# Will this change to a Trainium2 kernel pass its check?

The kernel runs 3 model parts in a row (unet, rnnt, qwen05) on the 8 cores of one Trainium2 chip. It is written with Tile and Bass and kept as a source tree under src/, which a build step joins into one file. The check builds it, runs it in the instruction-level simulator with the race detector on, and compares the outputs with a reference. The source before the change passes.

## The change

~~~diff
--- a/src/common/attend.py
+++ b/src/common/attend.py
@@ -18,7 +18,26 @@
     def fillers(bank, count):
         for _ in range(count):
             nc.tensor.matmul(bank, lhsT=k.c.ident[:], rhs=fill[0][:, 0:512], start=True, stop=True)
+    def shape(n):
+        it, ps, rows = items[n], scores[n % len(scores)], items[n].q.shape[1]
+        return it, ps, rows, it.shape, soft[0:rows, n, :], ps[0:rows, 0 : it.shape[0], 0 : it.shape[1]]
+    def score(n):
+        it, ps, rows, (_, width), _, _ = shape(n)
+        for x, (b, first, keys) in enumerate(it.keys):
+            more = it.masked and x == len(it.keys) - 1
+            mm = nc.tensor.matmul(ps[0:rows, b, first : first + keys.shape[1]], lhsT=it.q, rhs=keys, start=True, stop=not more)
+        if it.masked:
+            mm = nc.tensor.matmul(ps[:, 0, width - 128 : width], lhsT=k.c.ident[:], rhs=mask, start=False, stop=True)
+        scored[n] = s.pe.up(mm)
+    ahead = min(total, len(scores))
+    score(0)
     for step in range(total + lag + 1):
+        n = step
+        if n < total:
+            _, _, _, _, w, view = shape(n)
+            s.dve.wait(s.pe, scored[n])
+            peaks[n] = s.dve.up(nc.vector.tensor_reduce(out=w[:, 0:1], in_=view, axis=AX.XY, op=ALU.max, negate=True))
+        beside(s, step, False)
         n = step - lag
         if 0 <= n < total:
             it, bank, rows = items[n], banks(turns[n % 2]), items[n].q.shape[1]
@@ -36,26 +55,19 @@
             copied[n] = line, line.up(copy(pt[n % 2][:, 0 : tiles * rows], turn.view(bank, 128, tiles * rows)))
             if fill:
                 fillers(scores[n % len(scores)][:, 0, :], fill[1])
+            if n + ahead < total:
+                score(n + ahead)
         n = step
         if n < total:
-            it, ps, rows = items[n], scores[n % len(scores)], items[n].q.shape[1]
-            (count, width), w = it.shape, soft[0:rows, n, :]
-            view = ps[0:rows, 0:count, 0:width]
-            for x, (b, first, keys) in enumerate(it.keys):
-                more = it.masked and x == len(it.keys) - 1
-                mm = nc.tensor.matmul(ps[0:rows, b, first : first + keys.shape[1]], lhsT=it.q, rhs=keys, start=True, stop=not more)
-            if it.masked:
-                mm = nc.tensor.matmul(ps[:, 0, width - 128 : width], lhsT=k.c.ident[:], rhs=mask, start=False, stop=True)
-            scored[n] = s.pe.up(mm)
-            s.dve.wait(s.pe, scored[n])
-            peaks[n] = s.dve.up(nc.vector.tensor_reduce(out=w[:, 0:1], in_=view, axis=AX.XY, op=ALU.max, negate=True))
-            beside(s, step, False)
+            _, _, rows, (count, width), w, view = shape(n)
             s.act.wait(s.dve, peaks[n])
             if n >= len(p):
                 s.act.wait(s.pe, turned[n - len(p)])
             out = p[n % len(p)][0:rows, 0 : width * count].rearrange("p (b c) -> p b c", c=width)
             exps[n] = s.act.up(nc.scalar.activation(out=out, in_=view, func=ACTF.Exp, bias=w[:, 0:1], scale=1.0, accum_out=w[:, 1:2]))
         beside(s, step, True)
+        if step + 1 < ahead:
+            score(step + 1)
         n = step - lag - 1
         if n >= 0:
             it, rows = items[n], items[n].q.shape[1]
--- a/src/common/stream.py
+++ b/src/common/stream.py
@@ -1,7 +1,7 @@
 from typing import NamedTuple
 from src.common.arena import BYTES
 RING = 4
-PIECE = 340_000
+PIECE = 250_000
 class Load(NamedTuple):
     tensor: object
     out: object
--- a/src/qwen05/config.py
+++ b/src/qwen05/config.py
@@ -9,9 +9,9 @@
 HID = 608
 HT = ((0, 128), (128, 128), (256, 128), (384, 128), (512, 96))
 EPS = 1e-6
-FILL = 10
-STEP_FILL = (1, 3)
-WARM = (3, 6, 2, 0)
+FILL = 6
+STEP_FILL = (1, 2)
+WARM = (0, 6, 2, 0)
 ROW, MIX, PART, LANES = 0, 1, 2, 4
 OUT = 8
 FIRST = 640
--- a/src/qwen05/heads.py
+++ b/src/qwen05/heads.py
@@ -33,7 +33,7 @@
                 norm.step(s, steps[step, late])
         scores = [k.arena.pairs[x][:, b : b + 1, :] for x in (0, 3) for b in range(2)]
         fill = (self.w.v[:].rearrange("p t c -> p (t c)"), *cf.STEP_FILL)
-        done = attend.run(k, s, self.items(), p.p, p.pt, h.soft, p.mask[:], scores, (4, 5), (2, 0), 0, 4, lambda n: n > 1, fill, beside)
+        done = attend.run(k, s, self.items(), p.p, p.pt, h.soft, p.mask[:], scores, (4, 5), (2, 0), 0, 3, lambda n: n > 1, fill, beside)
         for t in range(2):
             s.finished(s.dve, done[3 - 2 * t], h.mix[t])
     def send(self):
--- a/src/qwen05/tables.py
+++ b/src/qwen05/tables.py
@@ -26,14 +26,14 @@
         for i in (0, 2):
             s.dve.up(v.tensor_scalar_mul(p.cols[:, i : i + 1], p.cols[:, i : i + 1], 0.125))
 def angles(k, p):
-    nc, v, psum = k.nc, k.nc.vector, k.arena.over(5, 6)
+    nc, v, psum = k.nc, k.nc.vector, k.arena.over(6)
     dve = [*p.angles, *p.angles4, p.cos, p.sin, *psum]
     with order.section(k, pe=[k.c.ident, *p.angles4, *psum], dve=dve) as s:
         for n, (src, wide, out, signs) in enumerate(((p.angles[0], p.angles4[0], p.cos, (1, 1)), (p.angles[1], p.angles4[1], p.sin, (-1, 1)))):
             for b in range(4):
                 count = s.dve.up(v.tensor_scalar_mul(wide[:, :, b, :], src[:], float(signs[b % 2])))
             s.pe.wait(s.dve, count)
-            ps = k.arena.banks(5 + n).bitcast(BF16)
+            ps = k.arena.banks(6 + n).bitcast(BF16)
             for i in range(4):
                 mm = nc.tensor.transpose(ps[:, i * 128 : i * 128 + 128], wide[:, i, :, :].rearrange("p b c -> p (b c)"), k.c.ident[:])
             s.dve.wait(s.pe, s.pe.up(mm))
--- a/src/schedule.py
+++ b/src/schedule.py
@@ -19,27 +19,25 @@
     send, beside = k.stream.send, k.stream.beside
     def in_unet(stage):
         if stage == "conv1":
-            send(unet_load.second(k, u) + [by_sp] + rnnt_load.w_in(k, r, 0, 1))
+            send(unet_load.second(k, u) + [by_sp] + rnnt_load.w_in(k, r, 1, 2))
             beside(values + rnnt_load.first(k, r))
             qwen_tables.fixed(k, q)
         elif stage == "norm3":
             rnnt_layer.prepare(k, r)
         elif stage == "conv2":
-            send(rnnt_load.w_in(k, r, 1, 3))
+            send(rnnt_load.w_in(k, r, 2, 5))
             beside(qwen_load.vectors(k, q))
         elif stage == "heads":
-            send(rnnt_load.second(k, r)[:1] + unet_load.fourth(k, u) + rnnt_load.w_in(k, r, 3, 5))
+            send(unet_load.fourth(k, u) + rnnt_load.second(k, r)[:1])
         elif stage == "residual":
-            k.stream.early = 2
             send(rnnt_load.second(k, r)[1:] + rnnt_load.third(k, r))
-            k.stream.early = 0
     def ahead():
         calls = rnnt_layer.ahead(k, r)
+        qwen_tables.angles(k, q)
         gates.append(k.stream.opened)
         return calls, [r.w_back, r.state0, *k.arena.over(4)]
     def in_qwen(i, stage):
         if stage == "start":
-            qwen_tables.angles(k, q)
             fill.run(k, k.arena.pairs[2], r.w_in, qwen_config.FILL)
         elif i == 0 and stage == "project b":
             send(qwen_load.up(k, w[0], 0))
@@ -55,7 +53,7 @@
         elif i == 1 and stage == "up a":
             send(qwen_load.down(k, w[1], 1))
     with tc.manual_schedule(), k.x.open(u.shared + q.shared):
-        send(unet_load.first(k, u))
+        send(unet_load.first(k, u) + rnnt_load.w_in(k, r, 0, 1))
         beside(unet_load.rows(k, u)[1])
         by_sp, alike, values = unet_load.third(k, u)
         beside(alike)
--- a/src/unet/config.py
+++ b/src/unet/config.py
@@ -6,8 +6,8 @@
 HEAD = 64
 LAST = 512
 MINE = 96
-STEP_FILL = (1, 2)
-FILL = (6, 5, 3)
+STEP_FILL = (1, 1)
+FILL = (2, 3, 2)
 RESID, MIX, ROWS = 10, 5, 3
 SPLIT = (4, 6)
 GAINS = ("g_r1", "b_r1", "b_c1c", "time", "g_r2", "b_r2", "b_c2c", "g_at", "b_at", "b_o")
--- a/src/unet/heads.py
+++ b/src/unet/heads.py
@@ -15,15 +15,8 @@
     parts["act"] += [p.soft, *p.p, *p.pt]
     parts["dve"] += [p.soft, *p.pt, p.last]
     with order.section(k, **parts) as s:
-        q, keys = project.emit(k, s, p)
-        ready = s.act.n, s.dve.n
-        def beside(s, step, late):
-            if late and step == 0:
-                s.pe.wait(s.act, ready[0])
-                s.pe.wait(s.dve, ready[1])
-        s.pe.wait(s.act, q)
-        s.pe.wait(s.dve, keys)
-        counts = attend.run(k, s, items(p), p.p, p.pt, p.soft, None, [k.arena.pairs[n] for n in (0, 3, 2)], (2, 3), (2, 3), 448, 3, fill=(p.every[0][0], *cf.STEP_FILL), beside=beside)
+        beside = project.emit(k, s, p)
+        counts = attend.run(k, s, items(p), p.p, p.pt, p.soft, None, [k.arena.pairs[n] for n in (0, 3, 2)], (2, 3), (2, 3), 448, 2, fill=(p.every[0][0], *cf.STEP_FILL), beside=beside)
         for t in range(6):
             s.finished(s.dve, counts[t], p.mix[t])
     k.x.scatter([(cf.MIX, p.mixes[16 * t : 16 * t + 16, :, :], p.mix[t][:]) for t in range(6)], "R (S s) d -> S s R d")
--- a/src/unet/project.py
+++ b/src/unet/project.py
@@ -12,41 +12,63 @@
 def uses(k, p):
     banks, every = k.arena.over(), p.every[0]
     return dict(
-        pe=[p.qrows, k.c.ident, p.wqk, p.wk2, p.wq2, p.wv, p.mine, *every, *banks], act=[*banks, p.q, p.q2, p.k2, p.bq8, p.qcols],
+        pe=[p.qrows, k.c.ident, p.wqk, p.wk2, p.wq2, p.wv, p.mine, *every, *banks], act=[*banks, p.q, p.q2, p.k2, p.v, p.bq8, p.qcols],
         dve=[*banks, p.k, p.v, p.qcols, p.bq8, p.bv], pool=[p.mine, *every])
 def emit(k, s, p):
-    nc, v, pairs, every = k.nc, k.nc.vector, k.arena.pairs, p.every[0]
+    nc, v, pairs, every, tiles = k.nc, k.nc.vector, k.arena.pairs, p.every[0], range(cf.KT)
     turned = columns.to_columns(k, s, p.qcols[:], [p.qrows[:]], 2)
     s.dve.wait(s.dve, turned)
     v.tensor_scalar_mul(p.bq8[0:64, 0:1], p.qcols[0:64, 0:1], 0.125)
     s.act.wait(s.dve, s.dve.up(v.tensor_scalar_mul(p.bq8[:, 1:2], p.qcols[:, 2:3], 0.125)))
     own_positions(k, s, p, every)
-    for t in range(cf.KT):
-        for w, pair in ((p.wqk, pairs[0]), (p.wk2, pairs[3])):
-            for b in range(2):
-                mm = nc.tensor.matmul(pair[:, b, 0 : cf.HALF], lhsT=w[:, t, :], rhs=every[t][:, b * cf.HALF : (b + 1) * cf.HALF], start=t == 0, stop=t == cf.KT - 1)
-                if pair is pairs[0] and t == b == 0:
-                    k.stream.open(mm)
-            if t == cf.KT - 1:
-                s.pe.up(mm)
-    own, both = s.pe.n - 1, s.pe.n
+    def product(pair, w, t):
+        for b in range(2):
+            mm = nc.tensor.matmul(pair[:, b, 0 : cf.HALF], lhsT=w[:, t, :], rhs=every[t][:, b * cf.HALF : (b + 1) * cf.HALF], start=t == 0, stop=t == cf.KT - 1)
+            if pair is pairs[0] and t == b == 0:
+                k.stream.open(mm)
+        return mm
+    def value(b, t):
+        for r in range(2):
+            at = (2 * b + r) * 128
+            out = k.arena.banks(3 + b)[:, r * 192 : r * 192 + 192]
+            mm = nc.tensor.matmul(out, lhsT=every[t][:, at : at + 128], rhs=p.wv[:, t, :], start=t == 0, stop=t == cf.KT - 1, skip_group_check=True)
+        return mm
+    for t in tiles:
+        own = product(pairs[0], p.wqk, t)
+        if t == cf.KT - 1:
+            own = s.pe.up(own)
+        both = product(pairs[3], p.wk2, t)
+        if t < 2:
+            for b in range(3):
+                value(b, t)
+    both = s.pe.up(both)
+    for t in (2, 3):
+        for b in range(3):
+            value(b, t)
     s.act.wait(s.pe, own)
-    q = s.act.up(nc.scalar.activation(out=p.q[:].rearrange(TWO, b=2), in_=pairs[0][0:64, :, 0 : cf.HALF], func=ACTF.Identity, scale=0.125, bias=p.bq8[0:64, 0:1]))
     s.dve.wait(s.pe, own)
-    keys = s.dve.up(v.tensor_scalar(out=p.k[:].rearrange(TWO, b=2), in0=pairs[0][64:128, :, 0 : cf.HALF], scalar1=p.qcols[64:128, 0:1], scalar2=None, op0=ALU.add))
+    s.pe.wait(s.act, s.act.up(nc.scalar.activation(out=p.q[:].rearrange(TWO, b=2), in_=pairs[0][0:64, :, 0 : cf.HALF], func=ACTF.Identity, scale=0.125, bias=p.bq8[0:64, 0:1])))
+    s.pe.wait(s.dve, s.dve.up(v.tensor_scalar(out=p.k[:].rearrange(TWO, b=2), in0=pairs[0][64:128, :, 0 : cf.HALF], scalar1=p.qcols[64:128, 0:1], scalar2=None, op0=ALU.add)))
     s.act.wait(s.pe, both)
     s.act.up(nc.scalar.activation(out=p.k2[:].rearrange(TWO, b=2), in_=pairs[3][:, :, 0 : cf.HALF], func=ACTF.Identity, scale=1.0, bias=p.qcols[:, 1:2]))
-    for b in range(3):
-        ps = k.arena.banks(3 + b)
-        for r in range(2):
-            at = (2 * b + r) * 128
-            mm = matmul.accumulate(k, ps[:, r * 192 : r * 192 + 192], ((every[t][:, at : at + 128], p.wv[:, t, :]) for t in range(cf.KT)))
-        s.dve.wait(s.pe, s.pe.up(mm))
-        s.dve.up(v.tensor_copy(p.v[:, 2 * b : 2 * b + 2, :], ps[:, 0 : cf.HALF].rearrange("p (r c) -> p r c", r=2)))
-    ps = k.arena.banks(2)[:, 0 : cf.MINE]
-    s.pe.wait(s.pool, s.pool.n)
-    s.pe.wait(s.dve, turned)
-    s.act.wait(s.pe, s.pe.up(matmul.accumulate(k, ps, ((p.wq2[:, t, :], p.mine[:, t, :]) for t in range(cf.KT)))))
-    s.act.up(nc.scalar.activation(out=p.q2[:], in_=ps, func=ACTF.Identity, scale=0.125, bias=p.bq8[:, 1:2]))
-    return q, keys
+    alone = s.act.n
+    copied = []
+    def copy(line, copy, b):
+        copied.append((line, line.up(copy(p.v[:, 2 * b : 2 * b + 2, :], k.arena.banks(3 + b)[:, 0 : cf.HALF].rearrange("p (r c) -> p r c", r=2)))))
+    def beside(s, step, late):
+        if step == 0 and not late:
+            for b in (2, 0, 1):
+                line = s.dve if b == 1 else s.act
+                line.wait(s.pe, s.pe.up(value(b, cf.KT - 1)))
+                copy(line, v.tensor_copy if b == 1 else nc.scalar.copy, b)
+            ps = k.arena.banks(2)[:, 0 : cf.MINE]
+            s.pe.wait(s.pool, s.pool.n)
+            s.pe.wait(s.dve, turned)
+            s.act.wait(s.pe, s.pe.up(matmul.accumulate(k, ps, ((p.wq2[:, t, :], p.mine[:, t, :]) for t in tiles))))
+            s.act.up(nc.scalar.activation(out=p.q2[:], in_=ps, func=ACTF.Identity, scale=0.125, bias=p.bq8[:, 1:2]))
+            s.pe.wait(s.act, alone)
+        elif step == 1 and late:
+            for line, n in copied:
+                s.pe.wait(line, n)
+    return beside
 
~~~

## Review

The change moves score products ahead in attend.py, interleaves value products in project.py, moves angles to banks 6 and 7, and reorders loads. Which instructions does attend.run issue before the change, and on which counts does each wait?

~~~text
$ cat -n src/common/attend.py | sed -n '1,70p'
1	from typing import NamedTuple
2	from concourse import mybir
3	from src.common import matmul
4	from src.common import turn
5	ALU, ACTF, AX = mybir.AluOpType, mybir.ActivationFunctionType, mybir.AxisListType
6	class Item(NamedTuple):
7	    q: object
8	    keys: list
9	    shape: tuple
10	    masked: bool
11	    values: list
12	    bias: object
13	    out: object
14	def run(k, s, items, p, pt, soft, mask, scores, turns, outs, at, lag, by_act=lambda n: n % 3 != 1, fill=None, beside=lambda s, step, late: None):
15	    nc, banks = k.nc, k.arena.banks
16	    total = len(items)
17	    scored, peaks, exps, turned, copied, inverse, mixed, done = ([None] * total for _ in range(8))
18	    def fillers(bank, count):
19	        for _ in range(count):
20	            nc.tensor.matmul(bank, lhsT=k.c.ident[:], rhs=fill[0][:, 0:512], start=True, stop=True)
21	    for step in range(total + lag + 1):
22	        n = step - lag
23	        if 0 <= n < total:
24	            it, bank, rows = items[n], banks(turns[n % 2]), items[n].q.shape[1]
25	            tiles, w = len(it.values), soft[0:rows, n, :]
26	            if n == 0 and fill:
27	                fillers(banks(turns[1]), fill[2])
28	            if n >= 2 and turns == outs:
29	                s.pe.wait(s.dve, done[n - 2])
30	            s.pe.wait(s.act, exps[n])
31	            turned[n] = s.pe.up(turn.blocks(k, bank, [p[n % len(p)][0:rows, r * 128 : r * 128 + 128] for r in range(tiles)], rows))
32	            s.dve.wait(s.act, exps[n])
33	            inverse[n] = s.dve.up(nc.vector.reciprocal(w[:, 2:3], w[:, 1:2]))
34	            line, copy = (s.act, nc.scalar.copy) if by_act(n) else (s.dve, nc.vector.tensor_copy)
35	            line.wait(s.pe, turned[n])
36	            copied[n] = line, line.up(copy(pt[n % 2][:, 0 : tiles * rows], turn.view(bank, 128, tiles * rows)))
37	            if fill:
38	                fillers(scores[n % len(scores)][:, 0, :], fill[1])
39	        n = step
40	        if n < total:
41	            it, ps, rows = items[n], scores[n % len(scores)], items[n].q.shape[1]
42	            (count, width), w = it.shape, soft[0:rows, n, :]
43	            view = ps[0:rows, 0:count, 0:width]
44	            for x, (b, first, keys) in enumerate(it.keys):
45	                more = it.masked and x == len(it.keys) - 1
46	                mm = nc.tensor.matmul(ps[0:rows, b, first : first + keys.shape[1]], lhsT=it.q, rhs=keys, start=True, stop=not more)
47	            if it.masked:
48	                mm = nc.tensor.matmul(ps[:, 0, width - 128 : width], lhsT=k.c.ident[:], rhs=mask, start=False, stop=True)
49	            scored[n] = s.pe.up(mm)
50	            s.dve.wait(s.pe, scored[n])
51	            peaks[n] = s.dve.up(nc.vector.tensor_reduce(out=w[:, 0:1], in_=view, axis=AX.XY, op=ALU.max, negate=True))
52	            beside(s, step, False)
53	            s.act.wait(s.dve, peaks[n])
54	            if n >= len(p):
55	                s.act.wait(s.pe, turned[n - len(p)])
56	            out = p[n % len(p)][0:rows, 0 : width * count].rearrange("p (b c) -> p b c", c=width)
57	            exps[n] = s.act.up(nc.scalar.activation(out=out, in_=view, func=ACTF.Exp, bias=w[:, 0:1], scale=1.0, accum_out=w[:, 1:2]))
58	        beside(s, step, True)
59	        n = step - lag - 1
60	        if n >= 0:
61	            it, rows = items[n], items[n].q.shape[1]
62	            ps, w = banks(outs[n % 2])[0:rows, at : at + 64], soft[0:rows, n, :]
63	            if n >= 2 and turns != outs:
64	                s.pe.wait(s.dve, done[n - 2])
65	            s.pe.wait(*copied[n])
66	            mixed[n] = s.pe.up(matmul.accumulate(k, ps, ((pt[n % 2][:, r * rows : r * rows + rows], v) for r, v in enumerate(it.values))))
67	            s.dve.wait(s.pe, mixed[n])
68	            s.dve.wait(s.dve, inverse[n])
69	            done[n] = s.dve.up(nc.vector.scalar_tensor_tensor(out=it.out, in0=ps, scalar=w[:, 2:3], in1=it.bias, op0=ALU.mult, op1=ALU.add))
70	    return done
~~~

The read showed counts per engine line. Which waits guard the projections and the banks in src/unet/project.py before the change?

~~~text
$ cat -n src/unet/project.py | sed -n '1,51p'
1	from concourse import bass, mybir
2	from src.common import columns
3	from src.common import matmul
4	from src.unet import config as cf
5	ALU, ACTF = mybir.AluOpType, mybir.ActivationFunctionType
6	TWO = "p (b c) -> p b c"
7	def own_positions(k, s, p, every):
8	    pid = k.nc.gpsimd.partition_id()
9	    for t in range(cf.KT):
10	        src = every[t][:].rearrange("p (n r s) -> p n r s", r=8, s=16)[:, :, bass.ds(pid, 1), :]
11	        s.pool.up(k.nc.gpsimd.tensor_copy(p.mine[:, t, :].rearrange("p (n r s) -> p n r s", r=1, s=16), src))
12	def uses(k, p):
13	    banks, every = k.arena.over(), p.every[0]
14	    return dict(
15	        pe=[p.qrows, k.c.ident, p.wqk, p.wk2, p.wq2, p.wv, p.mine, *every, *banks], act=[*banks, p.q, p.q2, p.k2, p.bq8, p.qcols],
16	        dve=[*banks, p.k, p.v, p.qcols, p.bq8, p.bv], pool=[p.mine, *every])
17	def emit(k, s, p):
18	    nc, v, pairs, every = k.nc, k.nc.vector, k.arena.pairs, p.every[0]
19	    turned = columns.to_columns(k, s, p.qcols[:], [p.qrows[:]], 2)
20	    s.dve.wait(s.dve, turned)
21	    v.tensor_scalar_mul(p.bq8[0:64, 0:1], p.qcols[0:64, 0:1], 0.125)
22	    s.act.wait(s.dve, s.dve.up(v.tensor_scalar_mul(p.bq8[:, 1:2], p.qcols[:, 2:3], 0.125)))
23	    own_positions(k, s, p, every)
24	    for t in range(cf.KT):
25	        for w, pair in ((p.wqk, pairs[0]), (p.wk2, pairs[3])):
26	            for b in range(2):
27	                mm = nc.tensor.matmul(pair[:, b, 0 : cf.HALF], lhsT=w[:, t, :], rhs=every[t][:, b * cf.HALF : (b + 1) * cf.HALF], start=t == 0, stop=t == cf.KT - 1)
28	                if pair is pairs[0] and t == b == 0:
29	                    k.stream.open(mm)
30	            if t == cf.KT - 1:
31	                s.pe.up(mm)
32	    own, both = s.pe.n - 1, s.pe.n
33	    s.act.wait(s.pe, own)
34	    q = s.act.up(nc.scalar.activation(out=p.q[:].rearrange(TWO, b=2), in_=pairs[0][0:64, :, 0 : cf.HALF], func=ACTF.Identity, scale=0.125, bias=p.bq8[0:64, 0:1]))
35	    s.dve.wait(s.pe, own)
36	    keys = s.dve.up(v.tensor_scalar(out=p.k[:].rearrange(TWO, b=2), in0=pairs[0][64:128, :, 0 : cf.HALF], scalar1=p.qcols[64:128, 0:1], scalar2=None, op0=ALU.add))
37	    s.act.wait(s.pe, both)
38	    s.act.up(nc.scalar.activation(out=p.k2[:].rearrange(TWO, b=2), in_=pairs[3][:, :, 0 : cf.HALF], func=ACTF.Identity, scale=1.0, bias=p.qcols[:, 1:2]))
39	    for b in range(3):
40	        ps = k.arena.banks(3 + b)
41	        for r in range(2):
42	            at = (2 * b + r) * 128
43	            mm = matmul.accumulate(k, ps[:, r * 192 : r * 192 + 192], ((every[t][:, at : at + 128], p.wv[:, t, :]) for t in range(cf.KT)))
44	        s.dve.wait(s.pe, s.pe.up(mm))
45	        s.dve.up(v.tensor_copy(p.v[:, 2 * b : 2 * b + 2, :], ps[:, 0 : cf.HALF].rearrange("p (r c) -> p r c", r=2)))
46	    ps = k.arena.banks(2)[:, 0 : cf.MINE]
47	    s.pe.wait(s.pool, s.pool.n)
48	    s.pe.wait(s.dve, turned)
49	    s.act.wait(s.pe, s.pe.up(matmul.accumulate(k, ps, ((p.wq2[:, t, :], p.mine[:, t, :]) for t in range(cf.KT)))))
50	    s.act.up(nc.scalar.activation(out=p.q2[:], in_=ps, func=ACTF.Identity, scale=0.125, bias=p.bq8[:, 1:2]))
51	    return q, keys
~~~

In project.py lines 39-45, value groups each ran to completion before the next. The change interleaves them. Which banks do arena pairs 0, 2, 3 and banks 2 to 5 occupy?

~~~text
$ cat -n src/common/arena.py | sed -n '1,56p'
1	from concourse import mybir
2	F32, BF16 = mybir.dt.float32, mybir.dt.bfloat16
3	BYTES = {F32: 4, BF16: 2}
4	BANK = 512
5	KB = 1024
6	SIZE = 207 * KB + 512
7	REGIONS = {
8	    "consts": (0, 1.75),
9	    "tables": (1.75, 11.25),
10	    "unet out": (11.25, 12.5),
11	    "unet weights": (12.5, 27.5),
12	    "rnnt rows": (12.5, 15.25),
13	    "qwen first": (15.25, 22.5),
14	    "rnnt weights": (27.5, 109),
15	    "unet gathers": (54, 62),
16	    "unet convs": (62, 68.5),
17	    "qwen weights 1": (27.5, 70.5),
18	    "qwen half 0": (70.75, 97.75),
19	    "qwen shared": (97.75, 109),
20	    "qwen half 1": (109, 141.5),
21	    "unet work": (109, 145.5),
22	    "rnnt work": (109, 141.5),
23	    "rnnt vectors": (145.5, 151.5),
24	    "rnnt state": (165.5, 166.25),
25	    "rnnt out": (22.5, 27.5),
26	    "unet slots": (151.75, 161.75),
27	    "qwen weights 0": (162, 205),
28	    "zeros": (162, 164),
29	    "unet more": (164, 165.5),
30	    "angles": (205, 207.5),
31	    "qwen slots": (162, 190),
32	}
33	class Arena:
34	    def __init__(self, tc):
35	        self.nc = tc.nc
36	        self.slab = self.nc.alloc_sbuf_tensor("arena", [128, SIZE], mybir.dt.uint8)
37	        self.base = self.nc.sbuf_base - SIZE
38	        sizes = {0: 2, 2: 1, 3: 1, 4: 2, 6: 2}
39	        self.psum = {n: self.nc.alloc_psum_tensor(f"banks{n}", [128, count, BANK], F32) for n, count in sizes.items()}
40	        self.pairs = {n // 2: self.psum[n] for n in (0, 4, 6)}
41	    def banks(self, n):
42	        return self.psum[n][:, 0, :] if n in self.psum else self.psum[n - 1][:, 1, :]
43	    def over(self, *banks):
44	        return [t for n, t in self.psum.items() if not banks or {n, n + t.shape[1] - 1} & set(banks)]
45	    def region(self, name):
46	        return Region(self, *(int(kb * KB) for kb in REGIONS[name]))
47	class Region:
48	    def __init__(self, arena, at, end):
49	        self.arena, self.at, self.end = arena, at, end
50	    def __call__(self, name, shape, dtype):
51	        size = BYTES[dtype]
52	        for n in shape[1:]:
53	            size *= n
54	        at, self.at = self.at, self.at + -(-size // 32) * 32
55	        assert at % 32 == 0 and self.at <= self.end, (name, self.at / KB, self.end / KB)
56	        return self.arena.nc.alloc_sbuf_tensor_at(name, list(shape), dtype, offset=self.arena.base + at)
~~~

Unet heads decides who uses the projections. Which items, key slices and value slices does src/unet/heads.py hand to attend.run, in which order?

~~~text
$ cat -n src/unet/heads.py | sed -n '1,29p'
1	from src.common import attend
2	from src.common import order
3	from src.unet import config as cf
4	from src.unet import project
5	def item(p, q, keys, first, out):
6	    halves = [(b, 0, keys[:, b * cf.HALF : (b + 1) * cf.HALF]) for b in range(2)]
7	    return attend.Item(q=q, keys=halves, shape=(2, cf.HALF), masked=False, values=[p.v[:, r, first : first + cf.HEAD] for r in range(6)], bias=p.bv[0 : q.shape[1], first : first + cf.HEAD], out=out)
8	def items(p):
9	    own = [item(p, p.q[:, t * 128 : t * 128 + 128], p.k, 0, p.mix[t][:]) for t in range(6)]
10	    rows = [slice(j * cf.HEAD, (j + 1) * cf.HEAD) for j in range(2)]
11	    return own + [item(p, p.q2[x, :], p.k2[x, :], cf.HEAD * (j + 1), p.last[:, x]) for j, x in enumerate(rows)]
12	def run(k, p):
13	    parts = project.uses(k, p)
14	    parts["pe"] += [p.q, p.k, p.q2, p.k2, p.v, *p.p, *p.pt]
15	    parts["act"] += [p.soft, *p.p, *p.pt]
16	    parts["dve"] += [p.soft, *p.pt, p.last]
17	    with order.section(k, **parts) as s:
18	        q, keys = project.emit(k, s, p)
19	        ready = s.act.n, s.dve.n
20	        def beside(s, step, late):
21	            if late and step == 0:
22	                s.pe.wait(s.act, ready[0])
23	                s.pe.wait(s.dve, ready[1])
24	        s.pe.wait(s.act, q)
25	        s.pe.wait(s.dve, keys)
26	        counts = attend.run(k, s, items(p), p.p, p.pt, p.soft, None, [k.arena.pairs[n] for n in (0, 3, 2)], (2, 3), (2, 3), 448, 3, fill=(p.every[0][0], *cf.STEP_FILL), beside=beside)
27	        for t in range(6):
28	            s.finished(s.dve, counts[t], p.mix[t])
29	    k.x.scatter([(cf.MIX, p.mixes[16 * t : 16 * t + 16, :, :], p.mix[t][:]) for t in range(6)], "R (S s) d -> S s R d")
~~~

Interleaved value groups share one bank with start flags. What do the docs pages say of the start flag, the zero region and skip_group_check?

~~~text
$ grep -rnE 'skip_group_check|zero.region|start=True|start flag|pending.zero' docs
(library or docs, not printed)
~~~

The arena puts pairs 0, 2, 3 on banks 0-1, 4-5, 6-7 and banks 2, 3 alone. Docs page 02-psum.md, near lines 105-173, treats start flags. When a second group starts in a bank with the first still open, what becomes of the first partial sum?

~~~text
$ cat -n docs/trainium-docs/memories/02-psum.md | sed -n '104,174p'
(library or docs, not printed)
~~~

By the docs page, a second start clears the bits of its whole bank on the 32-partition quadrants that it writes, so the next start=False product of a first group still open there overwrites its sum, with no group-check error once that check is skipped. Hazards named: clobbered value sums in banks 3-5, early score overwrites, angles on banks 6-7, early w_in loads over unet memory. What order of sends and sections does src/schedule.py set?

~~~text
$ cat -n src/schedule.py | sed -n '1,79p'
1	from src.common import fill
2	from src.common.kernel import Kernel
3	from src.qwen05 import config as qwen_config
4	from src.qwen05 import layer as qwen_layer
5	from src.qwen05 import load as qwen_load
6	from src.qwen05 import norm as qwen_norm
7	from src.qwen05 import plan as qwen_plan
8	from src.qwen05 import tables as qwen_tables
9	from src.rnnt import layer as rnnt_layer
10	from src.rnnt import load as rnnt_load
11	from src.rnnt import plan as rnnt_plan
12	from src.unet import layer as unet_layer
13	from src.unet import load as unet_load
14	from src.unet import plan as unet_plan
15	def run(tc, ins, outs):
16	    k = Kernel(tc, ins, outs)
17	    u, r, q = unet_plan.Plan(k), rnnt_plan.Plan(k), qwen_plan.Plan(k)
18	    w = [qwen_plan.Weights(k, i) for i in range(2)]
19	    send, beside = k.stream.send, k.stream.beside
20	    def in_unet(stage):
21	        if stage == "conv1":
22	            send(unet_load.second(k, u) + [by_sp] + rnnt_load.w_in(k, r, 0, 1))
23	            beside(values + rnnt_load.first(k, r))
24	            qwen_tables.fixed(k, q)
25	        elif stage == "norm3":
26	            rnnt_layer.prepare(k, r)
27	        elif stage == "conv2":
28	            send(rnnt_load.w_in(k, r, 1, 3))
29	            beside(qwen_load.vectors(k, q))
30	        elif stage == "heads":
31	            send(rnnt_load.second(k, r)[:1] + unet_load.fourth(k, u) + rnnt_load.w_in(k, r, 3, 5))
32	        elif stage == "residual":
33	            k.stream.early = 2
34	            send(rnnt_load.second(k, r)[1:] + rnnt_load.third(k, r))
35	            k.stream.early = 0
36	    def ahead():
37	        calls = rnnt_layer.ahead(k, r)
38	        gates.append(k.stream.opened)
39	        return calls, [r.w_back, r.state0, *k.arena.over(4)]
40	    def in_qwen(i, stage):
41	        if stage == "start":
42	            qwen_tables.angles(k, q)
43	            fill.run(k, k.arena.pairs[2], r.w_in, qwen_config.FILL)
44	        elif i == 0 and stage == "project b":
45	            send(qwen_load.up(k, w[0], 0))
46	        elif i == 0 and stage == "up a":
47	            send(qwen_load.down(k, w[0], 0) + qwen_load.projections(k, w[1], 1))
48	        elif i == 0 and stage == "up b":
49	            send(qwen_load.gate(k, w[1], 1))
50	        elif i == 1 and stage == "project a":
51	            send(qwen_load.mixed(k, w[1], 1, 0) + qwen_load.mixed(k, w[1], 1, 1))
52	        elif i == 1 and stage == "project b":
53	            send(qwen_load.up(k, w[1], 1))
54	            k.rows(1, enumerate(q.out1))
55	        elif i == 1 and stage == "up a":
56	            send(qwen_load.down(k, w[1], 1))
57	    with tc.manual_schedule(), k.x.open(u.shared + q.shared):
58	        send(unet_load.first(k, u))
59	        beside(unet_load.rows(k, u)[1])
60	        by_sp, alike, values = unet_load.third(k, u)
61	        beside(alike)
62	        k.table("Silu")
63	        gates = []
64	        unet_layer.run(k, u, in_unet, ahead)
65	        send(qwen_load.mixed(k, w[0], 0, 0) + qwen_load.mixed(k, w[0], 0, 1), gates * 2)
66	        k.table("Sigmoid")
67	        gates = rnnt_layer.steps(k, r, u.y, u.yrows, u.yout)
68	        unet_layer.send(k, u)
69	        send(qwen_load.gate(k, w[0], 0, 0, 3) + rnnt_load.fourth(k, r) + qwen_load.projections(k, w[0], 0) + qwen_load.gate(k, w[0], 0, 3), gates)
70	        k.table("Exp")
71	        qwen_tables.vectors(k, q)
72	        rnnt_layer.mlp(k, r, u.yrows)
73	        k.x.arrive(hold=True)
74	        k.store(0, u.slots, range(6))
75	        qwen_norm.first(k, q, r.yrows, r)
76	        qwen_layer.run(k, q, w, in_qwen)
77	        k.behind_sends()
78	        for h in q.halves:
79	            k.rows(2, zip(h.tiles, h.slots), k.nc.scalar if h.g else None)
~~~

The load hazard depends on sizes. Which tiles does src/rnnt/plan.py place in the rnnt weights region, at which offsets, and which share bytes with the unet gathers and convs regions?

~~~text
$ cat -n src/rnnt/plan.py | sed -n '1,29p'
1	from src.common.arena import BF16, F32
2	from src.rnnt.config import GROUPS, VECTORS
3	COUNT = sum(n for _, n in VECTORS)
4	class Plan:
5	    def __init__(self, k):
6	        put = k.arena.region("rnnt weights")
7	        self.w_in, self.w_back = put("r_win", [128, 5, 2560], BF16), put("r_wback", [128, 5, 2560], BF16)
8	        self.w_o = put("r_wo", [128, 5, 640], BF16)
9	        self.w_up, self.w_down = put("r_wup", [128, 5, 1280], BF16), put("r_wdown", [128, 10, 640], BF16)
10	        put = k.arena.region("rnnt vectors")
11	        self.rows, self.cols = put("r_rows", [COUNT, 128], BF16), put("r_cols", [128, COUNT], F32)
12	        self.bias = put("r_bias", [64, 2, 640], BF16)
13	        self.hc = [put("r_h0", [16, 640], BF16), put("r_c0", [16, 640], BF16)]
14	        put = k.arena.region("rnnt rows")
15	        self.yrows = put("r_yrows", [64, 640], BF16)
16	        put = k.arena.region("rnnt work")
17	        state = k.arena.region("rnnt state")
18	        self.state0, self.cell, self.seed = state("r_state0", [128, 80], BF16), state("r_cell", [128, 5, 16], F32), state("r_seed", [128, 20], BF16)
19	        group = lambda name, n=1: [put(f"r_{name}{g}", [128, n * len(tiles), 16], F32) for g, tiles in enumerate(GROUPS)]
20	        self.sig, self.cand, self.out, self.fc, self.ig = group("sig", 3), group("cand"), group("out"), group("fc"), group("ig")
21	        self.trail = put("r_trail", [128, 5, 64], BF16)
22	        self.stats, self.mv, self.w = put("r_stats", [64, 2, 6], F32), put("r_mv", [64, 2], F32), put("r_w", [64, 8], F32)
23	        self.hn, self.h = put("r_hn", [64, 640], BF16), put("r_h", [128, 5, 64], BF16)
24	        self.sq, self.scaled = put("r_sq", [64, 640], BF16), put("r_scaled", [64, 640], BF16)
25	        self.hid = put("r_hid", [128, 10, 64], BF16)
26	        at, self.col = 0, {}
27	        for name, n in VECTORS:
28	            self.col[name] = self.cols[:, at : at + n]
29	            at += n
~~~

The plan and the arena close the load hazard for w_in: 25600 bytes from 27.5 KB end at 52.5, before gathers at 54. The attention change also reaches the other caller. Which items, score banks, turn banks and beside work does src/qwen05/heads.py hand over?

~~~text
$ cat -n src/qwen05/heads.py | sed -n '1,43p'
1	from src.common import attend
2	from src.common import order
3	from src.qwen05 import config as cf
4	class Heads(order.Stage):
5	    def __init__(self, k, p, h, w, norm=None, behind=False):
6	        self.k, self.p, self.h, self.w, self.norm, self.behind = k, p, h, w, norm, behind
7	    def items(self):
8	        p, h, out = self.p, self.h, []
9	        for n in range(4):
10	            j, t = n % 2, h.tiles[1 - n // 2]
11	            rows, own = slice(j * cf.HEAD, (j + 1) * cf.HEAD), 128 * (t % 2 + 1)
12	            keys = [(0, cf.HALF * f.g, f.k[rows, :]) for f in p.halves[: h.g]] + [(0, cf.HALF * h.g, h.k[rows, 0:own])]
13	            values = [p.halves[r // 2].v[:, r % 2, rows] for r in range(t + 1)]
14	            q = h.q[rows, t % 2 * 128 : t % 2 * 128 + 128]
15	            out.append(attend.Item(q=q, keys=keys, shape=(1, 128 * (t + 1)), masked=True, values=values, bias=p.bv[:, self.w.layer, rows], out=h.mix[t % 2][:, rows]))
16	        return out
17	    def uses(self):
18	        k, p, h = self.k, self.p, self.h
19	        psum, known = k.arena.over(0, 2, 4, 6), [x for f in p.halves[: h.g + 1] for x in (f.k, f.v)]
20	        parts = dict(pe=[h.q, self.w.v, *known, p.mask, k.c.ident, *p.p, *p.pt, *psum], act=[*psum, h.soft, *p.p, *p.pt], dve=[*psum, h.soft, *p.pt, p.bv])
21	        for line, tensors in (self.norm.uses() if self.norm else {}).items():
22	            parts[line] = parts.get(line, []) + tensors
23	        return parts
24	    def emit(self, s):
25	        k, p, h, norm = self.k, self.p, self.h, self.norm
26	        for line, n in h.ready if self.behind else ():
27	            s.pe.wait(line, n)
28	        steps = {(0, False): 1, (1, True): 2} if norm else {}
29	        if norm:
30	            norm.step(s, 0)
31	        def beside(s, step, late):
32	            if (step, late) in steps:
33	                norm.step(s, steps[step, late])
34	        scores = [k.arena.pairs[x][:, b : b + 1, :] for x in (0, 3) for b in range(2)]
35	        fill = (self.w.v[:].rearrange("p t c -> p (t c)"), *cf.STEP_FILL)
36	        done = attend.run(k, s, self.items(), p.p, p.pt, h.soft, p.mask[:], scores, (4, 5), (2, 0), 0, 4, lambda n: n > 1, fill, beside)
37	        for t in range(2):
38	            s.finished(s.dve, done[3 - 2 * t], h.mix[t])
39	    def send(self):
40	        k, h = self.k, self.h
41	        if self.norm:
42	            self.norm.send()
43	        k.x.scatter([(h.lane + cf.MIX, h.mixes[16 * t : 16 * t + 16, :, :], h.mix[t][:]) for t in (1, 0)], "R (S s) d -> S s R d")
~~~

The value products decide the answer. In src/unet/config.py, how many channel tiles KT are there, and how wide is HALF, so that the start and stop flags can be traced?

~~~text
$ cat -n src/unet/config.py | sed -n '1,13p'
1	T = 768
2	C = 640
3	OWN = 80
4	KT = 5
5	HALF = 384
6	HEAD = 64
7	LAST = 512
8	MINE = 96
9	STEP_FILL = (1, 2)
10	FILL = (6, 5, 3)
11	RESID, MIX, ROWS = 10, 5, 3
12	SPLIT = (4, 6)
13	GAINS = ("g_r1", "b_r1", "b_c1c", "time", "g_r2", "b_r2", "b_c2c", "g_at", "b_at", "b_o")
~~~

Unet KT is 5. Angles now runs right after the rnnt ahead call and transposes into banks 6 and 7. Which banks does the rnnt code name?

~~~text
$ grep -rnE 'BANKS|banks\(|BANK\b|over\(|AHEAD|start=|skip_group' src/rnnt
src/rnnt/first.py:6:BANK = 0
src/rnnt/first.py:8:    v, psum, banks = k.nc.vector, k.arena.over(BANK), k.arena.banks
src/rnnt/first.py:10:        for rows, out, bank in ((p.hc[0], p.state0[:], BANK), (p.hc[1], p.cell[:].rearrange("p t s -> p (t s)"), BANK + 1)):
src/rnnt/first.py:11:            s.dve.wait(s.pe, s.pe.up(turn.blocks(k, banks(bank), [rows[:, m * 128 : m * 128 + 128] for m in range(cf.KT)], cf.SEQ)))
src/rnnt/first.py:12:            s.dve.up(v.tensor_copy(out, turn.view(banks(bank), 128, cf.KT * cf.SEQ)))
src/rnnt/first.py:14:        s.dve.wait(s.dve, columns.to_columns(k, s, p.cols[:], [p.rows[:]], BANK))
src/rnnt/first.py:22:    with order.section(k, pe=[p.seed, p.state0, p.w_back, k.c.ident, *k.arena.over(*cf.BANKS)]) as s:
src/rnnt/config.py:8:BANKS = (3, 4, 5)
src/rnnt/config.py:9:AHEAD = 76
src/rnnt/lstm.py:8:    ps = k.arena.pairs[2][:].rearrange("p b c -> p (b c)") if g else k.arena.banks(cf.BANKS[0])
src/rnnt/lstm.py:11:    return k.nc.tensor.matmul(out, lhsT=lhs, rhs=rhs, start=False, stop=True, skip_group_check=True)
src/rnnt/lstm.py:24:            mm = k.nc.tensor.matmul(out[:, lo : lo + n, :], lhsT=k.c.ident[:], rhs=rhs, start=True, stop=True, skip_group_check=True)
src/rnnt/lstm.py:35:    nc, v, a, psum = k.nc, k.nc.vector, k.nc.scalar, k.arena.over(*cf.BANKS)
src/rnnt/layer.py:10:    return first.ahead(k, p, cf.AHEAD)
src/rnnt/layer.py:23:        fill.emit(k, k.arena.banks(6), p.w_in, cf.FILL)
src/rnnt/project.py:9:def add(k, out, lhs, rhs, start=False):
src/rnnt/project.py:10:    return k.nc.tensor.matmul(out, lhsT=lhs, rhs=rhs, start=start, stop=True, skip_group_check=True)
src/rnnt/project.py:18:            add(k, out, k.c.ident[0 : cf.ROWS, 0 : cf.ROWS], x[0 : cf.ROWS, COLS[b]], start=True)
src/rnnt/up.py:8:    psum = k.arena.over(2, 4, 6)
src/rnnt/up.py:15:    s.dve.wait(s.pe, s.pe.up(turn.blocks(k, banks(2), tiles, n)))
src/rnnt/up.py:17:    ps = turn.view(banks(2), 128, cf.KT * n)
src/rnnt/up.py:24:        ps, bias = banks(4 + m % 4)[:, m // 4 * n : m // 4 * n + n], p.col["b_mup"][:, m : m + 1]
~~~

The listing gives BANKS = (3, 4, 5) in src/rnnt/config.py, but also banks 0 and 1 in first.py, bank 6 in layer.py, and bank 2 and banks 4 to 7 in up.py. Waits on entry to a critical section were not read and stay open. Does the comparison fail on the value sums lost in src/unet/project.py?

## Verdict

1. Value products: old project.py lines 39-45 finish r=0 before r=1 starts in a bank. The new value(b, t) alternates both with start at t=0. By 02-psum.md lines 111-112 and 156, the start of r=1 clears the bits of r=0, so r=0 at t=1 overwrites its t=0 sum. skip_group_check silences the error (line 173). Tiles r=0 of banks 3, 4, 5 lose one of KT=5 channel tiles. This fires: p.v is wrong for half the key blocks.
2. Early scores: score(n+3) follows the wait on exps[n]; score(1) follows the wait on alone; score(2) follows the waits on copied. Closed.
3. Bank 3 fillers at step 2 follow the copied waits of step 1. Closed.
4. Qwen: four score slots for four items, each issued before its reduction; bank 0 is reused only after exps. Closed.
5. Angles: over(6) covers banks 6 and 7; the sums of src/rnnt/lstm.py lie in 3, 4, 5. Closed inside those lines.
6. Loads: w_in ends at 52.5 KB, before gathers at 54 KB. Waits on entry to a critical section were not read; likely harmless, still open.
7. The risk of step 1 weighs most: no error, wrong numbers at the comparison.

Forecast: wrong values.

## The check

~~~text
tile_stack_unet_rnnt_qwen05.py: 47 modules, 1653 lines
Relative error of output 0 in the simulator: 1.267e-01
Relative error of output 1 in the simulator: 1.353e-01
Relative error of output 2 in the simulator: 1.651e-01
E   AssertionError: relative error 1.267274e-01 > 2e-2 in output 0
E   assert 0.1267274222518217 < 0.02
1 failed
~~~

## Finding the cause

The comparison did fail: output 0 has relative error 1.267e-01 against the limit 2e-2. Which start flag do the value lines of the changed src/unet/project.py carry, and what else is issued to banks 3 to 5 between their products?

~~~text
$ cat -n src/unet/project.py | sed -n '17,74p'
17	def emit(k, s, p):
18	    nc, v, pairs, every, tiles = k.nc, k.nc.vector, k.arena.pairs, p.every[0], range(cf.KT)
19	    turned = columns.to_columns(k, s, p.qcols[:], [p.qrows[:]], 2)
20	    s.dve.wait(s.dve, turned)
21	    v.tensor_scalar_mul(p.bq8[0:64, 0:1], p.qcols[0:64, 0:1], 0.125)
22	    s.act.wait(s.dve, s.dve.up(v.tensor_scalar_mul(p.bq8[:, 1:2], p.qcols[:, 2:3], 0.125)))
23	    own_positions(k, s, p, every)
24	    def product(pair, w, t):
25	        for b in range(2):
26	            mm = nc.tensor.matmul(pair[:, b, 0 : cf.HALF], lhsT=w[:, t, :], rhs=every[t][:, b * cf.HALF : (b + 1) * cf.HALF], start=t == 0, stop=t == cf.KT - 1)
27	            if pair is pairs[0] and t == b == 0:
28	                k.stream.open(mm)
29	        return mm
30	    def value(b, t):
31	        for r in range(2):
32	            at = (2 * b + r) * 128
33	            out = k.arena.banks(3 + b)[:, r * 192 : r * 192 + 192]
34	            mm = nc.tensor.matmul(out, lhsT=every[t][:, at : at + 128], rhs=p.wv[:, t, :], start=t == 0, stop=t == cf.KT - 1, skip_group_check=True)
35	        return mm
36	    for t in tiles:
37	        own = product(pairs[0], p.wqk, t)
38	        if t == cf.KT - 1:
39	            own = s.pe.up(own)
40	        both = product(pairs[3], p.wk2, t)
41	        if t < 2:
42	            for b in range(3):
43	                value(b, t)
44	    both = s.pe.up(both)
45	    for t in (2, 3):
46	        for b in range(3):
47	            value(b, t)
48	    s.act.wait(s.pe, own)
49	    s.dve.wait(s.pe, own)
50	    s.pe.wait(s.act, s.act.up(nc.scalar.activation(out=p.q[:].rearrange(TWO, b=2), in_=pairs[0][0:64, :, 0 : cf.HALF], func=ACTF.Identity, scale=0.125, bias=p.bq8[0:64, 0:1])))
51	    s.pe.wait(s.dve, s.dve.up(v.tensor_scalar(out=p.k[:].rearrange(TWO, b=2), in0=pairs[0][64:128, :, 0 : cf.HALF], scalar1=p.qcols[64:128, 0:1], scalar2=None, op0=ALU.add)))
52	    s.act.wait(s.pe, both)
53	    s.act.up(nc.scalar.activation(out=p.k2[:].rearrange(TWO, b=2), in_=pairs[3][:, :, 0 : cf.HALF], func=ACTF.Identity, scale=1.0, bias=p.qcols[:, 1:2]))
54	    alone = s.act.n
55	    copied = []
56	    def copy(line, copy, b):
57	        copied.append((line, line.up(copy(p.v[:, 2 * b : 2 * b + 2, :], k.arena.banks(3 + b)[:, 0 : cf.HALF].rearrange("p (r c) -> p r c", r=2)))))
58	    def beside(s, step, late):
59	        if step == 0 and not late:
60	            for b in (2, 0, 1):
61	                line = s.dve if b == 1 else s.act
62	                line.wait(s.pe, s.pe.up(value(b, cf.KT - 1)))
63	                copy(line, v.tensor_copy if b == 1 else nc.scalar.copy, b)
64	            ps = k.arena.banks(2)[:, 0 : cf.MINE]
65	            s.pe.wait(s.pool, s.pool.n)
66	            s.pe.wait(s.dve, turned)
67	            s.act.wait(s.pe, s.pe.up(matmul.accumulate(k, ps, ((p.wq2[:, t, :], p.mine[:, t, :]) for t in tiles))))
68	            s.act.up(nc.scalar.activation(out=p.q2[:], in_=ps, func=ACTF.Identity, scale=0.125, bias=p.bq8[:, 1:2]))
69	            s.pe.wait(s.act, alone)
70	        elif step == 1 and late:
71	            for line, n in copied:
72	                s.pe.wait(line, n)
73	    return beside
~~~

The value line 34 of the changed src/unet/project.py starts on t == 0 for both r, and lines 36-73 issue no other product to banks 3 to 5 between those of value. Does a start on r == 0 alone bring all three outputs within the limit?

The message names output 0, relative error 1.267e-01 against 2e-2. In src/unet/project.py line 34 value(b, t) sets start=t == 0 for both halves r of one bank. At t=0 the product of r=0 writes columns 0-191 and sets their bits; the product of r=1 then starts too and clears the bits of the whole bank. At t=1 the product of r=0 has start False on clear bits, so it overwrites the t=0 sum; r=1 adds properly. Columns r=0 of banks 3, 4 and 5 thus lack one of five channel tiles, and the copies at line 57 take these sums into p.v. The change set this off by interleaving the halves per t, where the old code ended one half before the next; skip_group_check kept the simulator silent.

~~~diff
--- a/src/unet/project.py
+++ b/src/unet/project.py
@@ -31,7 +31,7 @@
         for r in range(2):
             at = (2 * b + r) * 128
             out = k.arena.banks(3 + b)[:, r * 192 : r * 192 + 192]
-            mm = nc.tensor.matmul(out, lhsT=every[t][:, at : at + 128], rhs=p.wv[:, t, :], start=t == 0, stop=t == cf.KT - 1, skip_group_check=True)
+            mm = nc.tensor.matmul(out, lhsT=every[t][:, at : at + 128], rhs=p.wv[:, t, :], start=t == r == 0, stop=t == cf.KT - 1, skip_group_check=True)
         return mm
     for t in tiles:
         own = product(pairs[0], p.wqk, t)
~~~

The start of r=0 at t=0 clears the bank once; r=1 then overwrites clear columns, and both halves add from t=1 on. The three outputs likely fall under 2e-2 and the check passes, with the interleaving and early scores kept.

~~~text
tile_stack_unet_rnnt_qwen05.py: 47 modules, 1653 lines
Relative error of output 0 in the simulator: 2.669e-03
Relative error of output 1 in the simulator: 3.640e-03
Relative error of output 2 in the simulator: 4.242e-03
1 passed
~~~

## Why

In src/unet/project.py, value(b, t) of the changed kernel interleaved two sums, r=0 and r=1, in each of banks 3, 4 and 5, and both products at t=0 carried start=True. By docs/trainium-docs/memories/02-psum.md, a start clears the has_written bits of its whole bank on the 32-partition quadrants it writes, and start=False overwrites where a bit is clear; both halves write the same partitions, so r=0 at t=1 overwrote its t=0 sum. The copies took these sums into p.v. That run failed with 1.267e-01 in output 0; with start=t == r == 0 as the sole edit, the check passed with 2.669e-03.

In these runs, two value sums on the same partitions of one bank failed when the second started between the first one's products, and held when the first was finished beforehand or the second began without its own start.

Read before the verdict: src/common/attend.py:1-70, src/unet/project.py:1-51, src/common/arena.py:1-56, src/unet/heads.py:1-29, docs/trainium-docs/memories/02-psum.md:104-174, src/schedule.py:1-79, src/rnnt/plan.py:1-29, src/qwen05/heads.py:1-43, src/unet/config.py:1-13.
